# Will this change to a Trainium2 kernel pass its check?

The kernel runs 3 model parts in a row (dcn, ernie, nllbd) on the 8 cores of one Trainium2 chip. It is written with Tile and Bass and kept as a source tree under src/, which a build step joins into one file. The check builds it, runs it in the instruction-level simulator with the race detector on, and compares the outputs with a reference. The source before the change passes.

## The change

~~~diff
--- a/src/plan.py
+++ b/src/plan.py
@@ -8,13 +8,13 @@
     ("dcn.in", 0, 8), ("dcn.c0", 8, 13), ("dcn.d1", 12, 22), ("dcn.c1", 21, 27), ("dcn.d2", 26, 36),
     ("dcn.d3", 35, 40), ("dcn.c2", 39, 52), ("ernie.norm", 51, 63), ("ernie.qkv.a", 60, 69),
     ("ernie.attn.a", 66, 82), ("ernie.o.a", 79, 98), ("ernie.up.a", 96, 106), ("ernie.down.a", 103, 125),
-    ("ernie.out.a", 122, 127), ("nllbd.in", 124, 138), ("nllbd.qkv", 135, 140), ("nllbd.attn", 137, 150),
-    ("nllbd.o", 147, 155), ("nllbd.cq", 152, 161), ("nllbd.cattn", 158, 169), ("nllbd.co", 166, 174),
-    ("nllbd.up", 171, 187), ("nllbd.down", 184, 189), ("nllbd.out", 186, 217), ("end", 214, 217),
+    ("ernie.out.a", 122, 127), ("nllbd.in", 124, 138), ("nllbd.qkv", 135, 140), ("nllbd.attn", 137, 151),
+    ("nllbd.o", 148, 156), ("nllbd.cq", 153, 162), ("nllbd.cattn", 159, 170), ("nllbd.co", 167, 175),
+    ("nllbd.up", 172, 189), ("nllbd.down", 186, 191), ("nllbd.out", 188, 207), ("end", 204, 207),
 ]
 FILL = [
-    ("ernie.qkv.b", 69, 90), ("ernie.attn.b", 87, 120), ("nllbd.mem", 117, 143), ("ernie.o.b", 140, 180),
-    ("ernie.up.b", 178, 197), ("ernie.down.b", 194, 213), ("ernie.out.b", 210, 217), ("end.fill", 214, 217),
+    ("ernie.qkv.b", 69, 90), ("ernie.attn.b", 87, 120), ("nllbd.mem", 117, 143), ("ernie.o.b", 140, 162),
+    ("ernie.up.b", 159, 185), ("ernie.down.b", 182, 203), ("ernie.out.b", 200, 207), ("end.fill", 204, 207),
 ]
 STAGES = [Stage(*s) for s in LONG] + [Stage(*s, fills=True) for s in FILL]
 FIRST, LAST = "dcn.in", "end"
~~~

## Review

The diff alters the LONG and FILL stage tables in src/plan.py, moving boundaries of nllbd stages from nllbd.attn on, of end, of ernie.o.b and of later fill stages. This look asks which code in the same file consumes the start and end numbers.

~~~text
$ cat -n src/plan.py | sed -n '1,70p'
1	from dataclasses import replace
2	from src.common import consts
3	from src.common.arena import Stage
4	from src.dcn import plan as dcn
5	from src.ernie import plan as ernie
6	from src.nllbd import plan as nllbd
7	LONG = [
8	    ("dcn.in", 0, 8), ("dcn.c0", 8, 13), ("dcn.d1", 12, 22), ("dcn.c1", 21, 27), ("dcn.d2", 26, 36),
9	    ("dcn.d3", 35, 40), ("dcn.c2", 39, 52), ("ernie.norm", 51, 63), ("ernie.qkv.a", 60, 69),
10	    ("ernie.attn.a", 66, 82), ("ernie.o.a", 79, 98), ("ernie.up.a", 96, 106), ("ernie.down.a", 103, 125),
11	    ("ernie.out.a", 122, 127), ("nllbd.in", 124, 138), ("nllbd.qkv", 135, 140), ("nllbd.attn", 137, 150),
12	    ("nllbd.o", 147, 155), ("nllbd.cq", 152, 161), ("nllbd.cattn", 158, 169), ("nllbd.co", 166, 174),
13	    ("nllbd.up", 171, 187), ("nllbd.down", 184, 189), ("nllbd.out", 186, 217), ("end", 214, 217),
14	]
15	FILL = [
16	    ("ernie.qkv.b", 69, 90), ("ernie.attn.b", 87, 120), ("nllbd.mem", 117, 143), ("ernie.o.b", 140, 180),
17	    ("ernie.up.b", 178, 197), ("ernie.down.b", 194, 213), ("ernie.out.b", 210, 217), ("end.fill", 214, 217),
18	]
19	STAGES = [Stage(*s) for s in LONG] + [Stage(*s, fills=True) for s in FILL]
20	FIRST, LAST = "dcn.in", "end"
21	GROUPS = [*dcn.GROUPS, *ernie.GROUPS, *nllbd.GROUPS]
22	LANDING = "dcn.in"
23	LANDINGS = [s.name for s in (*dcn.landings(LANDING), *ernie.landings(LANDING), *nllbd.landings(LANDING))]
24	def slots():
25	    shared = [*consts.slots(FIRST, LAST, "ernie.qkv.b"), *(slot for group in GROUPS for slot in group.slots())]
26	    return shared + dcn.slots() + dcn.landings(LANDING) + ernie.slots() + ernie.landings(LANDING) + nllbd.slots() + nllbd.landings(LANDING)
27	def loads():
28	    d, e, n = dcn.loads(), ernie.loads(), nllbd.loads()
29	    held = lambda event, *groups: [replace(load, after=event) for group in groups for load in group]
30	    return [
31	        *d["c0"], *d["cols"],
32	        *held("dcn.x", d["d1"][:1]), *d["d1"][1:], *d["c1"], *d["d2"], *d["d3"], *d["rows"], *d["c2"],
33	        *e["cols"], *e["rope"], *e["heads"], *n["vectors"][:1], *e["out"][:2],
34	        *held("ernie.hT.a", e["out"][2:], n["vectors"][1:]),
35	        *held("ernie.mix.a", e["up"]),
36	        *held("ernie.h2T.a", e["down"], n["memory"], n["narrow"]),
37	        *held("nllbd.in", n["own"], n["mlp"][:1]),
38	        *held("nllbd.mix.own", n["cross"], n["mlp"][1:]),
39	    ]
~~~

The file showed that each tuple becomes a Stage from src.common.arena, with fills=True for FILL, and that slots come from consts and from the dcn, ernie and nllbd plans. This look, following that import, asks how src/common/arena.py turns stage numbers into placements and lifetimes.

~~~text
$ cat -n src/common/arena.py | sed -n '1,80p'
1	from dataclasses import dataclass
2	from src.common.dims import BANK, BANKS, P, size_of
3	ALIGN = 32
4	MARGIN = 10.0
5	OVERLAP = 4.0
6	@dataclass(frozen=True)
7	class Stage:
8	    name: str
9	    start: float
10	    end: float
11	    fills: bool = False
12	@dataclass(frozen=True)
13	class Slot:
14	    name: str
15	    shape: tuple
16	    dtype: object
17	    born: str
18	    dies: str
19	    copies: int = 1
20	    @property
21	    def stride(self) -> int:
22	        n = size_of(self.dtype)
23	        for d in self.shape[1:]:
24	            n *= d
25	        return -(-n // ALIGN) * ALIGN
26	    @property
27	    def nbytes(self) -> int:
28	        return self.stride * self.copies
29	def place(slots: list[Slot], stages: list[Stage]) -> tuple[dict[str, int], int]:
30	    at = {s.name: (i, s) for i, s in enumerate(stages)}
31	    life = {}
32	    for s in slots:
33	        (a, born), (b, dies) = at[s.born], at[s.dies]
34	        assert s.name not in life and born.start <= dies.end, s.name
35	        life[s.name] = (a, born, b, dies)
36	    def before(x, y) -> bool:
37	        (_, _, end, dies), (start, born, _, _) = x, y
38	        if dies.fills == born.fills:
39	            return end < start and dies.end <= born.start + OVERLAP
40	        return dies.end + MARGIN <= born.start
41	    def apart(x, y) -> bool:
42	        return before(x, y) or before(y, x)
43	    done: list[tuple[int, int, tuple]] = []
44	    offsets = {}
45	    for slot in sorted(slots, key=lambda s: (-s.nbytes, life[s.name][0], life[s.name][2])):
46	        mine = life[slot.name]
47	        busy = sorted((lo, hi) for lo, hi, other in done if not apart(mine, other))
48	        start = 0
49	        for lo, hi in busy:
50	            if start + slot.nbytes <= lo:
51	                break
52	            start = max(start, hi)
53	        offsets[slot.name] = start
54	        done.append((start, start + slot.nbytes, mine))
55	    return offsets, max(hi for _, hi, _ in done)
56	class Ring:
57	    def __init__(self, arena: "Arena", first: int, count: int):
58	        assert first + count <= BANKS
59	        self.arena, self.first, self.count, self.turn = arena, first, count, 0
60	    def next(self, shape, dtype, name: str = "ps"):
61	        nbytes = size_of(dtype)
62	        for d in shape[1:]:
63	            nbytes *= d
64	        wide = -(-nbytes // BANK)
65	        if self.turn % self.count + wide > self.count:
66	            self.turn = 0
67	        bank = self.first + self.turn % self.count
68	        self.turn = (self.turn + wide) % self.count
69	        return self.arena.bank(bank, shape, dtype, name)
70	class Arena:
71	    def __init__(self, sbuf, psum, slots: list[Slot], stages: list[Stage], limit: int):
72	        self.sbuf, self.psum = sbuf, psum
73	        self.slots = {s.name: s for s in slots}
74	        self.offsets, self.total = place(slots, stages)
75	        assert self.total <= limit, f"the plan takes {self.total} bytes of a partition, {limit} are there"
76	        self.tiles: dict[tuple[str, int], object] = {}
77	    def sb(self, name: str, copy: int = 0):
78	        slot = self.slots[name]
79	        copy %= slot.copies
80	        if (name, copy) not in self.tiles:
~~~

Lines 36-40 showed that a fill and a long slot may share bytes when one ends at least MARGIN 10 before the other begins. New pairs: nllbd.mem 143+10=153 against nllbd.cq 153 (formerly 152), and ernie.o.b 162+10=172 against nllbd.up 172 (formerly 180+10 against 171). Two hazards follow: the order of byte reuse and the total limit. What do tiles from sb carry in the rest of Arena?

~~~text
$ cat -n src/common/arena.py | sed -n '77,140p'
77	    def sb(self, name: str, copy: int = 0):
78	        slot = self.slots[name]
79	        copy %= slot.copies
80	        if (name, copy) not in self.tiles:
81	            offset = self.offsets[name] + copy * slot.stride
82	            tile = self.sbuf.tile(list(slot.shape), slot.dtype, offset=offset, name=f"{name.replace('.', '_')}_{copy}")
83	            self.tiles[name, copy] = tile
84	        return self.tiles[name, copy]
85	    def bank(self, bank: int, shape, dtype, name: str):
86	        assert shape[0] <= P
87	        return self.psum.tile(list(shape), dtype, offset=bank * BANK, name=name)
88	    def ring(self, first: int, count: int) -> Ring:
89	        return Ring(self, first, count)
~~~

The arena read showed placement depends on the stages at which slots are born and die. This look, from the stage names in the diff, asks which slots in src are born or die at ernie.o.b, nllbd.mem, nllbd.cq, nllbd.up, nllbd.down or nllbd.out.

~~~text
$ grep -rnE '\.o\.b|nllbd\.mem|nllbd\.cq|nllbd\.up|nllbd\.down|nllbd\.out|\.(start|end)\b' src
src/ernie/plan.py:50:        *(Slot(f"ernie.wo.{i}", (P, ALL_HEADS // 4, D), BF16, "dcn.c2" if i < 2 else "ernie.norm", "ernie.o.b") for i in range(4)),
src/ernie/plan.py:58:        Slot("ernie.y0T", (P, KD, MINE), BF16, "ernie.norm", "ernie.o.b"),
src/nllbd/plan.py:7:    Group("nllbd.turned", "turned", {f"nllbd_b_{n}": P for n in ("q", "k", "cq", "ck")}, "dcn.in", "ernie.norm", "nllbd.cq"),
src/nllbd/plan.py:9:        "nllbd.direct", "direct", {**{f"nllbd_{v}_{n}": D for n in "acm" for v in "gb"}, "nllbd_b_up": HIDDEN}, "ernie.qkv.a", "ernie.up.a", "nllbd.up"
src/nllbd/plan.py:11:    Group("nllbd.rows", "row", {"nllbd_b_cv": P, "nllbd_b_v": P, "nllbd_b_o": D, "nllbd_b_co": D, "nllbd_b_down": P}, "ernie.qkv.a", "", "nllbd.down"),
src/nllbd/plan.py:19:        Slot("nllbd.wup", (P, KD, HIDDEN), BF16, "nllbd.in", "nllbd.up"),
src/nllbd/plan.py:20:        Slot("nllbd.wd", (P, CORES, KH, P), BF16, "nllbd.o", "nllbd.down"),
src/nllbd/plan.py:21:        Slot("nllbd.mem", (P, MEM_BLOCKS, D), BF16, "ernie.up.a", "nllbd.mem"),
src/nllbd/plan.py:22:        Slot("nllbd.memT", (P, KD, MEMORY), BF16, "nllbd.mem", "nllbd.mem"),
src/nllbd/plan.py:23:        Slot("nllbd.ckT", (P, MEMORY), BF16, "nllbd.mem", "nllbd.cattn"),
src/nllbd/plan.py:24:        Slot("nllbd.cv", (P, MEM_BLOCKS, P), BF16, "nllbd.mem", "nllbd.cattn"),
src/nllbd/plan.py:25:        Slot("nllbd.x", (TOKENS, D), F32, "nllbd.o", "nllbd.out"),
src/nllbd/plan.py:26:        Slot("nllbd.stat", (TOKENS, 2, 6), F32, "nllbd.in", "nllbd.up"),
src/nllbd/plan.py:27:        Slot("nllbd.mv", (TOKENS, 2), F32, "nllbd.in", "nllbd.up"),
src/nllbd/plan.py:28:        Slot("nllbd.rstd", (TOKENS, 1), F32, "nllbd.in", "nllbd.up"),
src/nllbd/plan.py:29:        Slot("nllbd.h", (TOKENS, D), BF16, "nllbd.in", "nllbd.up"),
src/nllbd/plan.py:30:        Slot("nllbd.hT", (P, KD, TOKENS), BF16, "nllbd.in", "nllbd.up"),
src/nllbd/plan.py:38:        Slot("nllbd.hidT", (P, KH, TOKENS), BF16, "nllbd.up", "nllbd.up"),
src/nllbd/plan.py:39:        Slot("nllbd.last", (TOKENS, P), BF16, "nllbd.down", "nllbd.out"),
src/nllbd/plan.py:40:        Slot("nllbd.y", (TOKENS, D), BF16, "nllbd.out", "nllbd.out"),
src/nllbd/plan.py:47:        Slot("nllbd.hid.all", (P, CORES, KH, TOKENS), BF16, born, "nllbd.down"),
src/nllbd/plan.py:48:        Slot("nllbd.last.all", (TOKENS, CORES, P), BF16, born, "nllbd.out"),
src/nllbd/plan.py:54:    memory = [runs("nllbd.wck", "nllbd_w_ck"), runs("nllbd.wcv", "nllbd_w_cv"), whole("nllbd.mem", mem)]
src/nllbd/memory.py:5:    nc, mem, memT = kit.nc, kit.sb("nllbd.mem"), kit.sb("nllbd.memT")
src/schedule.py:55:    y1 = outputs.Output(kit, "out1.a", 1, A.cols.start, A.count, kit.sb("ernie.y.a")[:])
src/schedule.py:97:    yield from stage("nllbd.cq", narrow.norm(kit, high, kit.sb("nllbd.x"), "c"))
src/schedule.py:105:    yield from stage("nllbd.up", narrow.norm(kit, high, kit.sb("nllbd.x"), "m"))
src/schedule.py:112:    yield from stage("nllbd.down", nllbd_mlp.down(kit, high))
src/schedule.py:113:    yield from stage("nllbd.out", nllbd_leave.send(kit))
src/schedule.py:126:    yield from stage("nllbd.mem", memory.run(kit, low), light=True)
src/schedule.py:128:    yield from stage("ernie.o.b", oproj.run(kit, most, B))
src/schedule.py:136:    last = [outputs.Output(kit, f"out1.b{j}", 1, B.cols.start + 128 * j, 1, kit.sb("ernie.y.b")[16 * j : 16 * j + 16, :]) for j in range(B.count)]
src/common/arena.py:34:        assert s.name not in life and born.start <= dies.end, s.name
src/common/arena.py:39:            return end < start and dies.end <= born.start + OVERLAP
src/common/arena.py:40:        return dies.end + MARGIN <= born.start
src/common/norms.py:18:    ps = ring.next((P, tokens.stop - tokens.start), F32)
src/plan.py:12:    ("nllbd.o", 147, 155), ("nllbd.cq", 152, 161), ("nllbd.cattn", 158, 169), ("nllbd.co", 166, 174),
src/plan.py:13:    ("nllbd.up", 171, 187), ("nllbd.down", 184, 189), ("nllbd.out", 186, 217), ("end", 214, 217),
src/plan.py:16:    ("ernie.qkv.b", 69, 90), ("ernie.attn.b", 87, 120), ("nllbd.mem", 117, 143), ("ernie.o.b", 140, 180),
~~~

The Arena read showed sb gives a fixed-offset tile. The grep listed the dying slots: ernie.wo.0-3 and ernie.y0T at ernie.o.b, nllbd.mem and nllbd.memT at nllbd.mem; nllbd.hidT is born at nllbd.up, nllbd.last at nllbd.down, nllbd.y at nllbd.out. This look, from the src/schedule.py hits, asks in what order stages of both lists are issued.

~~~text
$ cat -n src/schedule.py | sed -n '62,141p'
62	        scale_rows(kit, kit.sb(f"ernie.{name}"), 8, "ernie_g_a", kit.nc.scalar.mul)
63	    rope.tables(kit, kit.ring(2, 2))
64	    kit.vec.turn("nllbd.turned", kit.ring(7, 1))
65	    yield 2.0, 0.0
66	    yield from landed("ernie.hT.all.a")
67	    kit.net.window(12.0)
68	    yield from stage("ernie.qkv.a", qkv.run(kit, kit.ring(4, 4), A))
69	    yield from stage("ernie.attn.a", attention.attend(kit, A, kit.ring(4, 2), kit.ring(6, 1), kit.ring(7, 1)))
70	    y0.send(1)
71	    yield from landed("ernie.mix.in.a", 9.5)
72	    kit.net.window(8.0)
73	    yield from stage("ernie.o.a", oproj.run(kit, high, A))
74	    y0.send(2)
75	    for name in ("wg", "wu"):
76	        scale_rows(kit, kit.sb(f"ernie.{name}"), 8, "ernie_g_m", kit.nc.vector.tensor_scalar_mul)
77	    kit.vec.cast("nllbd.direct")
78	    yield from landed("ernie.h2T.all.a", 9.5)
79	    kit.net.window(12.0)
80	    yield from stage("ernie.up.a", mlp.up(kit, high, A))
81	    yield from stage("ernie.down.a", mlp.down(kit, high, A))
82	    y0.own()
83	    yield from landed("ernie.part.in.a", 16.0)
84	    yield from stage("ernie.out.a", ernie_leave.run(kit, high, A))
85	    yield from stage("nllbd.in", nllbd_enter.run(kit))
86	    y0.send(2)
87	    yield from landed("nllbd.in", 3.0)
88	    kit.net.window(13.0)
89	    yield 0.0, 1.5
90	    yield from narrow.norm(kit, high, kit.sb("nllbd.in"), "a")
91	    yield from stage("nllbd.qkv", narrow.qkv(kit, high))
92	    yield from stage("nllbd.attn", attend.own(kit, high))
93	    y0.send(2)
94	    yield from landed("nllbd.mix.own", 9.0)
95	    kit.net.window(18.0)
96	    yield from stage("nllbd.o", residual.run(kit, high, "o", kit.sb("nllbd.in")))
97	    yield from stage("nllbd.cq", narrow.norm(kit, high, kit.sb("nllbd.x"), "c"))
98	    yield from narrow.cross_q(kit, high)
99	    yield from stage("nllbd.cattn", attend.cross(kit, high))
100	    y0.send(1)
101	    y1.send(1)
102	    yield from landed("nllbd.mix.cross", 4.0)
103	    kit.net.window(14.0)
104	    yield from stage("nllbd.co", residual.run(kit, high, "co", kit.sb("nllbd.x")))
105	    yield from stage("nllbd.up", narrow.norm(kit, high, kit.sb("nllbd.x"), "m"))
106	    yield from nllbd_mlp.up(kit, high)
107	    y0.finish()
108	    y1.own()
109	    y1.finish()
110	    yield from landed("nllbd.hid.all", 6.0)
111	    kit.net.window(99.0)
112	    yield from stage("nllbd.down", nllbd_mlp.down(kit, high))
113	    yield from stage("nllbd.out", nllbd_leave.send(kit))
114	    yield from landed("nllbd.last.all", 6.0)
115	    nllbd_leave.finish(kit)
116	def filling_chain(kit):
117	    low, most, landed = kit.ring(0, 4), kit.ring(0, 5), kit.net.landed
118	    def stage(name: str, chain, light: bool = False):
119	        kit.fill.light = light
120	        yield 0.0, 0.0
121	        kit.enter(name)
122	        yield from chain
123	    yield from landed("ernie.hT.all.b")
124	    yield from stage("ernie.qkv.b", qkv.run(kit, low, B))
125	    yield from stage("ernie.attn.b", attention.attend(kit, B, kit.ring(0, 4), kit.ring(4, 1), kit.ring(5, 1)))
126	    yield from stage("nllbd.mem", memory.run(kit, low), light=True)
127	    yield from landed("ernie.mix.in.b")
128	    yield from stage("ernie.o.b", oproj.run(kit, most, B))
129	    kit.fill.light = True
130	    yield from landed("ernie.h2T.all.b")
131	    yield from stage("ernie.up.b", mlp.up(kit, most, B), light=True)
132	    yield from stage("ernie.down.b", mlp.down(kit, most, B), light=True)
133	    yield from landed("ernie.part.in.b")
134	    yield from stage("ernie.out.b", ernie_leave.run(kit, most, B))
135	    kit.enter("end.fill")
136	    last = [outputs.Output(kit, f"out1.b{j}", 1, B.cols.start + 128 * j, 1, kit.sb("ernie.y.b")[16 * j : 16 * j + 16, :]) for j in range(B.count)]
137	    for do in (outputs.Output.send, outputs.Output.own, outputs.Output.finish):
138	        for part in last:
139	            do(part)
~~~

The stage-name grep pointed to the slots of src/nllbd/plan.py. This look asks which slots are born at nllbd.cq through nllbd.out, including slots made by helpers whose stage names the grep could not match.

~~~text
$ cat -n src/nllbd/plan.py | sed -n '1,70p'
1	from src.common.arena import Slot
2	from src.common.dims import BF16, CORES, D, F32, KD, P
3	from src.common.stream import blocks, runs, whole
4	from src.common.vectors import Group
5	from src.nllbd.config import ALL_HIDDEN, HEADS, HIDDEN, MEM_BLOCKS, MEMORY, TOKENS
6	GROUPS = [
7	    Group("nllbd.turned", "turned", {f"nllbd_b_{n}": P for n in ("q", "k", "cq", "ck")}, "dcn.in", "ernie.norm", "nllbd.cq"),
8	    Group(
9	        "nllbd.direct", "direct", {**{f"nllbd_{v}_{n}": D for n in "acm" for v in "gb"}, "nllbd_b_up": HIDDEN}, "ernie.qkv.a", "ernie.up.a", "nllbd.up"
10	    ),
11	    Group("nllbd.rows", "row", {"nllbd_b_cv": P, "nllbd_b_v": P, "nllbd_b_o": D, "nllbd_b_co": D, "nllbd_b_down": P}, "ernie.qkv.a", "", "nllbd.down"),
12	]
13	KH = HIDDEN // P
14	def slots() -> list[Slot]:
15	    narrow = {"wq": "qkv", "wk": "qkv", "wv": "qkv", "wcq": "cq", "wck": "mem", "wcv": "mem"}
16	    return [Slot(f"nllbd.{n}", (P, KD, P), BF16, "ernie.o.a" if last != "mem" else "ernie.up.a", f"nllbd.{last}") for n, last in narrow.items()] + [
17	        Slot("nllbd.wo", (P, KD, D), BF16, "nllbd.in", "nllbd.o"),
18	        Slot("nllbd.wco", (P, KD, D), BF16, "nllbd.o", "nllbd.co"),
19	        Slot("nllbd.wup", (P, KD, HIDDEN), BF16, "nllbd.in", "nllbd.up"),
20	        Slot("nllbd.wd", (P, CORES, KH, P), BF16, "nllbd.o", "nllbd.down"),
21	        Slot("nllbd.mem", (P, MEM_BLOCKS, D), BF16, "ernie.up.a", "nllbd.mem"),
22	        Slot("nllbd.memT", (P, KD, MEMORY), BF16, "nllbd.mem", "nllbd.mem"),
23	        Slot("nllbd.ckT", (P, MEMORY), BF16, "nllbd.mem", "nllbd.cattn"),
24	        Slot("nllbd.cv", (P, MEM_BLOCKS, P), BF16, "nllbd.mem", "nllbd.cattn"),
25	        Slot("nllbd.x", (TOKENS, D), F32, "nllbd.o", "nllbd.out"),
26	        Slot("nllbd.stat", (TOKENS, 2, 6), F32, "nllbd.in", "nllbd.up"),
27	        Slot("nllbd.mv", (TOKENS, 2), F32, "nllbd.in", "nllbd.up"),
28	        Slot("nllbd.rstd", (TOKENS, 1), F32, "nllbd.in", "nllbd.up"),
29	        Slot("nllbd.h", (TOKENS, D), BF16, "nllbd.in", "nllbd.up"),
30	        Slot("nllbd.hT", (P, KD, TOKENS), BF16, "nllbd.in", "nllbd.up"),
31	        Slot("nllbd.qT", (P, TOKENS), BF16, "nllbd.qkv", "nllbd.cattn"),
32	        Slot("nllbd.kT", (P, TOKENS), BF16, "nllbd.qkv", "nllbd.attn"),
33	        Slot("nllbd.v", (TOKENS, P), BF16, "nllbd.qkv", "nllbd.attn"),
34	        Slot("nllbd.p", (TOKENS, HEADS, MEMORY), BF16, "nllbd.attn", "nllbd.cattn"),
35	        Slot("nllbd.pT", (P, HEADS, MEM_BLOCKS, TOKENS), BF16, "nllbd.attn", "nllbd.cattn"),
36	        Slot("nllbd.sm", (TOKENS, 3, HEADS), F32, "nllbd.attn", "nllbd.cattn"),
37	        Slot("nllbd.mix", (P, TOKENS), BF16, "nllbd.attn", "nllbd.cattn"),
38	        Slot("nllbd.hidT", (P, KH, TOKENS), BF16, "nllbd.up", "nllbd.up"),
39	        Slot("nllbd.last", (TOKENS, P), BF16, "nllbd.down", "nllbd.out"),
40	        Slot("nllbd.y", (TOKENS, D), BF16, "nllbd.out", "nllbd.out"),
41	    ]
42	def landings(born: str) -> list[Slot]:
43	    return [
44	        Slot("nllbd.in", (P, D), BF16, born, "nllbd.o"),
45	        Slot("nllbd.mix.own", (P, CORES, TOKENS), BF16, born, "nllbd.o"),
46	        Slot("nllbd.mix.cross", (P, CORES, TOKENS), BF16, born, "nllbd.co"),
47	        Slot("nllbd.hid.all", (P, CORES, KH, TOKENS), BF16, born, "nllbd.down"),
48	        Slot("nllbd.last.all", (TOKENS, CORES, P), BF16, born, "nllbd.out"),
49	    ]
50	def loads():
51	    wd = lambda kit: kit.ins["nllbd_w_down"].rearrange("(r p c) n -> p r c n", p=P, c=KH)
52	    mem = lambda kit: kit.ins["nllbd_mem"].rearrange("(b p) d -> p b d", p=P)
53	    assert ALL_HIDDEN == CORES * HIDDEN
54	    memory = [runs("nllbd.wck", "nllbd_w_ck"), runs("nllbd.wcv", "nllbd_w_cv"), whole("nllbd.mem", mem)]
55	    narrow = [runs(f"nllbd.w{n}", f"nllbd_w_{n}") for n in ("q", "k", "v", "cq")]
56	    return {
57	        "vectors": [g.load() for g in GROUPS],
58	        "memory": memory,
59	        "narrow": narrow,
60	        "own": [blocks("nllbd.wo", "nllbd_w_o", KD, 0, D)],
61	        "cross": [blocks("nllbd.wco", "nllbd_w_co", KD, 0, D)],
62	        "mlp": [runs("nllbd.wup", "nllbd_w_up"), whole("nllbd.wd", wd)],
63	    }
~~~

The stage-name grep also pointed to src/ernie/plan.py lines 50 and 58, slots that die at ernie.o.b. This look asks for the complete list of ernie slots with births, deaths and shapes, including those whose death is a computed name.

~~~text
$ cat -n src/ernie/plan.py | sed -n '1,80p'
1	from src.common.arena import Slot
2	from src.common.dims import BF16, CORES, D, F32, HALF, KD, P
3	from src.common.stream import blocks
4	from src.common.vectors import Group
5	from src.ernie import rope
6	from src.ernie.config import A, ALL_HEADS, B, BLOCKS, HEADS, HIDDEN, MINE, TOKENS
7	GROUPS = [Group("ernie.cols", "turned", {"ernie_g_a": D, "ernie_g_m": D}, "dcn.in", "ernie.norm", "ernie.o.a")]
8	KH = HIDDEN // P
9	def chunk_slots(c) -> list[Slot]:
10	    at = lambda name: f"ernie.{name}.{c.name}"
11	    return [
12	        Slot(at("hT"), (P, KD, c.share), BF16, "ernie.norm", "ernie.norm"),
13	        Slot(at("raw"), (P, c.tokens), BF16, at("qkv"), at("qkv"), copies=3),
14	        Slot(at("rope"), (P, c.tokens), BF16, at("qkv"), at("qkv"), copies=4),
15	        Slot(at("vT"), (P, c.tokens), BF16, at("qkv"), at("qkv")),
16	        Slot(at("p"), (P, 1, TOKENS) if c.fills else (P, HEADS, c.tokens), BF16, at("attn"), at("attn"), copies=4 if c.fills else 2),
17	        Slot(at("pT"), (P, c.first + c.count, HEADS, P), BF16, at("attn"), at("attn"), copies=2),
18	        Slot(at("sm"), (P, 3, HEADS), F32, at("attn"), at("attn"), copies=4),
19	        Slot(at("mix"), (P, CORES, HEADS, c.share), BF16, at("attn"), at("attn")),
20	        Slot(at("x1T"), (P, KD, c.share), F32, at("o"), at("out")),
21	        Slot(at("sq"), (P, KD, c.share), BF16, at("o"), at("o")),
22	        Slot(at("ms"), (c.share, 1), F32, at("o"), at("o")),
23	        Slot(at("diag"), (c.share, c.share), F32, at("o"), at("o")),
24	        Slot(at("rstd"), (P, c.share), F32, at("o"), at("o")),
25	        Slot(at("h2T"), (P, KD, c.share), BF16, at("o"), at("o")),
26	        Slot(at("th"), (P, c.tokens), F32, at("up"), at("up"), copies=2),
27	        Slot(at("act"), (P, c.tokens), F32, at("up"), at("up"), copies=2),
28	        Slot(at("hidT"), (P, KH, c.tokens), BF16, at("up"), at("down")),
29	        Slot(at("part"), (P, CORES, KD, c.share), BF16, at("down"), at("down")),
30	        Slot(at("yT"), (P, KD, c.share), BF16, at("out"), at("out")),
31	        Slot(at("y"), (c.share, D), BF16, at("out"), "end" if c is A else "end.fill"),
32	    ]
33	def landings(born: str) -> list[Slot]:
34	    out = []
35	    for c in (A, B):
36	        at = lambda name: f"ernie.{name}.{c.name}"
37	        out += [
38	            Slot(at("hT.all"), (P, CORES, KD, c.share), BF16, born, at("qkv")),
39	            Slot(at("mix.in"), (P, CORES, HEADS, c.share), BF16, born, at("o")),
40	            Slot(at("h2T.all"), (P, CORES, KD, c.share), BF16, born, at("up")),
41	            Slot(at("part.in"), (P, CORES, KD, c.share), BF16, born, at("out")),
42	        ]
43	    return out
44	def slots() -> list[Slot]:
45	    qkv, attn, last = "ernie.qkv.b", "ernie.attn.b", "ernie.down.b"
46	    return chunk_slots(A) + chunk_slots(B) + [
47	        Slot("ernie.wq", (P, KD, HEADS * P), BF16, "dcn.in", qkv),
48	        Slot("ernie.wk", (P, KD, P), BF16, "dcn.in", qkv),
49	        Slot("ernie.wv", (P, KD, P), BF16, "dcn.in", qkv),
50	        *(Slot(f"ernie.wo.{i}", (P, ALL_HEADS // 4, D), BF16, "dcn.c2" if i < 2 else "ernie.norm", "ernie.o.b") for i in range(4)),
51	        Slot("ernie.wg", (P, KD, HIDDEN), BF16, "dcn.c2", "ernie.up.b"),
52	        Slot("ernie.wu", (P, KD, HIDDEN), BF16, "dcn.c2", "ernie.up.b"),
53	        Slot("ernie.wd", (P, KH, D), BF16, "dcn.c2", last),
54	        Slot("ernie.cs", (P, 2, BLOCKS, 64), BF16, "dcn.in", "ernie.norm"),
55	        Slot("ernie.cs2", (P, 2, BLOCKS, 64, 2), BF16, "ernie.norm", "ernie.norm"),
56	        Slot("ernie.cosT", (P, TOKENS), BF16, "ernie.norm", qkv),
57	        Slot("ernie.sinT", (P, TOKENS), BF16, "ernie.norm", qkv),
58	        Slot("ernie.y0T", (P, KD, MINE), BF16, "ernie.norm", "ernie.o.b"),
59	        Slot("ernie.junk", (P, HALF), BF16, "dcn.c2", "dcn.c2"),
60	        Slot("ernie.ss", (P, 2), F32, "dcn.c2", "ernie.norm"),
61	        Slot("ernie.diag", (P, MINE), F32, "ernie.norm", "ernie.norm"),
62	        Slot("ernie.rstd", (P, MINE), F32, "ernie.norm", "ernie.norm"),
63	        Slot("ernie.qT", (P, HEADS, TOKENS), BF16, "ernie.qkv.a", attn),
64	        Slot("ernie.kT", (P, TOKENS), BF16, "ernie.qkv.a", attn),
65	        Slot("ernie.v", (P, BLOCKS, P), BF16, "ernie.qkv.a", attn),
66	    ]
67	def loads():
68	    heads = [blocks("ernie.wq", "ernie_w_q", KD, 0, HEADS * P), blocks("ernie.wk", "ernie_w_k", KD, 0, P), blocks("ernie.wv", "ernie_w_v", KD, 0, P)]
69	    return {
70	        "cols": [g.load() for g in GROUPS],
71	        "rope": [rope.load()],
72	        "heads": heads,
73	        "out": [blocks(f"ernie.wo.{i}", "ernie_w_o", ALL_HEADS // 4, 0, D, row=i * 4 * P) for i in range(4)],
74	        "up": [blocks("ernie.wg", "ernie_w_gate", KD, 0, HIDDEN), blocks("ernie.wu", "ernie_w_up", KD, 0, HIDDEN)],
75	        "down": [blocks("ernie.wd", "ernie_w_down", KH, 0, D)],
76	    }
~~~

These lines showed hidT, last and y as the slots of src/nllbd/plan.py born at or after nllbd.up, and wo.0-3, y0T, mix.in.b, sq, ms, diag, rstd and h2T of chunk B as slots dying at ernie.o.b. From kit.enter and kit.fill in src/schedule.py, this look asks where entering is defined, and where limit and dims are set.

~~~text
$ grep -rnE 'filling_chain|def enter|\bFill\b|place\(|Arena\(|STAGES|LONG|limit|light|^(A|B|D|KD|P|HALF|MINE|TOKENS|HIDDEN|ALL_HIDDEN|HEADS|ALL_HEADS|CORES|BLOCKS|MEM_BLOCKS|MEMORY|BANKS?)\b.*=' src
src/ernie/config.py:2:BLOCKS = 6
src/ernie/config.py:4:MINE = BLOCKS * SHARE
src/ernie/config.py:5:TOKENS = 128 * BLOCKS
src/ernie/config.py:6:HEADS = 2
src/ernie/config.py:8:ALL_HEADS = 16
src/ernie/config.py:9:HIDDEN = 384
src/ernie/config.py:30:A, B = Chunk("a", 0, 2, False), Chunk("b", 2, 4, True)
src/nllbd/config.py:1:TOKENS = 96
src/nllbd/config.py:2:MEMORY = 384
src/nllbd/config.py:3:MEM_BLOCKS = 3
src/nllbd/config.py:4:HEADS = 2
src/nllbd/config.py:6:HIDDEN = 512
src/nllbd/config.py:7:ALL_HIDDEN = 4096
src/schedule.py:6:from src.common.weave import Fill, weave
src/schedule.py:20:        kit = Kit(tc, ins, outs, sbuf, psum, plan.STAGES, plan.slots(), plan.loads())
src/schedule.py:26:            kit.fill = Fill(kit.clock, filling_chain(kit))
src/schedule.py:116:def filling_chain(kit):
src/schedule.py:118:    def stage(name: str, chain, light: bool = False):
src/schedule.py:119:        kit.fill.light = light
src/schedule.py:126:    yield from stage("nllbd.mem", memory.run(kit, low), light=True)
src/schedule.py:129:    kit.fill.light = True
src/schedule.py:131:    yield from stage("ernie.up.b", mlp.up(kit, most, B), light=True)
src/schedule.py:132:    yield from stage("ernie.down.b", mlp.down(kit, most, B), light=True)
src/dcn/config.py:1:TOKENS = 128
src/dcn/config.py:3:BLOCKS = 8
src/dcn/config.py:4:HIDDEN = 1024
src/common/kit.py:15:        self.arena = Arena(sbuf, psum, slots, stages, SBUF_LIMIT)
src/common/kit.py:25:    def enter(self, stage: str) -> None:
src/common/outputs.py:6:    return kit.nc.dram_tensor(name.replace(".", "_"), [blocks, CORES, SHARE, D], BF16)[:, :, :, :]
src/common/arena.py:29:def place(slots: list[Slot], stages: list[Stage]) -> tuple[dict[str, int], int]:
src/common/arena.py:71:    def __init__(self, sbuf, psum, slots: list[Slot], stages: list[Stage], limit: int):
src/common/arena.py:74:        self.offsets, self.total = place(slots, stages)
src/common/arena.py:75:        assert self.total <= limit, f"the plan takes {self.total} bytes of a partition, {limit} are there"
src/common/arena.py:82:            tile = self.sbuf.tile(list(slot.shape), slot.dtype, offset=offset, name=f"{name.replace('.', '_')}_{copy}")
src/common/dims.py:2:P = 128
src/common/dims.py:3:CORES = 8
src/common/dims.py:5:D = 1024
src/common/dims.py:6:KD = D // P
src/common/dims.py:7:BANK = 2048
src/common/dims.py:8:BANKS = 8
(56 lines in all)
~~~

The grep gave D 1024, KD 8, nllbd TOKENS 96, ernie TOKENS 768, and placed Kit.enter at src/common/kit.py line 25 and the passing of SBUF_LIMIT to Arena at line 15. This look, from those hits, asks whether entering a stage orders accesses or only records them.

~~~text
$ cat -n src/common/kit.py | sed -n '1,70p'
1	from src.common.arena import Arena
2	from src.common.stream import Stream
3	from src.common.weave import Clock
4	SBUF_LIMIT = 207 * 1024
5	def whole(tensor):
6	    return tensor[tuple(slice(None) for _ in tensor.shape)]
7	class Kit:
8	    def __init__(self, tc, ins, outs, sbuf, psum, stages, slots, loads):
9	        self.tc, self.nc = tc, tc.nc
10	        self.ins = {name: whole(t) for name, t in ins.items()}
11	        self.outs = [whole(t) for t in outs]
12	        self.stages = {s.name for s in stages}
13	        self.entered: set[str] = set()
14	        self.clock, self.long_done = Clock(), False
15	        self.arena = Arena(sbuf, psum, slots, stages, SBUF_LIMIT)
16	        self.stream = Stream(self, loads)
17	        self.sb, self.ring = self.arena.sb, self.arena.ring
18	        self.log: list[tuple[str, float]] = []
19	        self.rank = self.tc.nc.sync.partition_id()
20	        self.parity = self.rank % 2
21	        self.parity_dve = self.tc.nc.vector.partition_id() % 2
22	        self.fill = None
23	        self.net = None
24	        self.vec = None
25	    def enter(self, stage: str) -> None:
26	        assert stage in self.stages, stage
27	        self.entered.add(stage)
28	        self.log.append((stage, self.clock.now))
29	        self.stream.pump()
30	    def end_long(self) -> None:
31	        self.long_done = True
32	    def born(self, slot: str) -> bool:
33	        return self.arena.slots[slot].born in self.entered
34	    def event(self, name: str, inst=None) -> None:
35	        self.stream.event(name, inst)
~~~

Kit.enter lines 25-29 check the stage's name, record it and pump the load stream, and use no number of the table; SBUF_LIMIT is 207*1024. This look, from the import in src/schedule.py line 6, asks how the clock decides which chain's instructions are emitted next.

~~~text
$ cat -n src/common/weave.py | sed -n '1,80p'
1	class Clock:
2	    def __init__(self):
3	        self.now = 0.0
4	    def until(self, when: float, share: float = 0.0):
5	        yield 0.0, max(0.0, when - self.now), share
6	REST = 2.5
7	LEAST = 1.8
8	class Fill:
9	    def __init__(self, clock: Clock, chain):
10	        self.clock, self.chain, self.light, self.ready = clock, chain, False, 0.0
11	    def spend(self, budget: float, end: float, only_light: bool) -> None:
12	        while budget > 0.0 and self.ready < max(end, self.clock.now + 0.1) and not (only_light and not self.light):
13	            self.clock.now = max(self.clock.now, self.ready)
14	            unit = next(self.chain, None)
15	            if unit is None:
16	                return
17	            busy, gap, *network = unit
18	            if network:
19	                self.ready = self.clock.now + gap
20	            else:
21	                budget -= busy + gap
22	                self.clock.now += busy + gap
23	def weave(clock: Clock, long, fill: Fill, warm, at_end) -> None:
24	    for busy, gap, *share in long:
25	        clock.now += busy
26	        end = clock.now + gap
27	        if share:
28	            fill.spend(share[0], end, False)
29	        elif gap >= LEAST:
30	            fill.spend(gap, end, True)
31	        warm(end - clock.now - REST)
32	        clock.now = max(clock.now, end)
33	    at_end()
34	    fill.spend(1e9, 1e9, False)
~~~

Hazards left: ernie.o.b slots now permitted to share with nllbd.hidT, last and y; and the total, since up.b slots lose reuse against attn, o and cq, and down.b slots against co. From the import in src/plan.py line 4, this look asks what src/dcn/plan.py frees before the late stages.

~~~text
$ cat -n src/dcn/plan.py | sed -n '1,70p'
1	from concourse import bass
2	from src.common.arena import Slot
3	from src.common.dims import BF16, D, F32, HALF, KD, P
4	from src.common.stream import Load, whole
5	from src.common.vectors import Group
6	from src.dcn.config import HIDDEN, OWN, TOKENS, WHO
7	KO, KH = OWN // P, HIDDEN // P
8	GROUPS = [
9	    Group("dcn.cols", "turned", {"dcn_b_c0": OWN, "dcn_b_d1": HIDDEN, "dcn_b_c1": OWN, "dcn_b_d2": OWN}, "dcn.in", "dcn.in", "dcn.d2"),
10	    Group("dcn.rows", "row", dict.fromkeys(("dcn_b_c2", "dcn_b_n", "dcn_b_d3"), D), "dcn.in", "", "dcn.c2"),
11	]
12	WEIGHTS = {"c0": (KD, OWN, "c0"), "d1": (KD, HIDDEN, "d1"), "c1": (KD, OWN, "c1"), "d2": (2 * KH, OWN, "d2"), "c2": (KD, D, "c2"), "d3": (KO, D, "d3")}
13	def pieces(name: str) -> list[tuple[str, int, int]]:
14	    k_tiles, columns, _ = WEIGHTS[name]
15	    if name == "d3":
16	        return [(f"dcn.d3.{i}", 0, i * HALF) for i in range(2)]
17	    return [(f"dcn.{name}.{i}", k, c) for i, (k, c) in enumerate((k, c) for k in range(0, k_tiles, KD) for c in range(0, columns, HALF))]
18	def slots() -> list[Slot]:
19	    out = []
20	    for name, (k_tiles, _, stage) in WEIGHTS.items():
21	        out += [Slot(slot, (P, min(k_tiles, KD), HALF), BF16, "dcn.in", f"dcn.{stage}") for slot, _, _ in pieces(name)]
22	    return out + [
23	        Slot("dcn.x", (P, D), BF16, "dcn.in", "dcn.c2"),
24	        Slot("dcn.x.other", (P, D), BF16, "dcn.in", "dcn.in"),
25	        Slot("dcn.xT", (P, WHO, KD, TOKENS), BF16, "dcn.in", "dcn.d1"),
26	        Slot("dcn.firstT", (P, WHO, KO, TOKENS), BF16, "dcn.in", "dcn.c1"),
27	        Slot("dcn.x1T", (P, WHO, KO, TOKENS), BF16, "dcn.c0", "dcn.c1"),
28	        Slot("dcn.x2T", (P, WHO, KO, TOKENS), BF16, "dcn.c1", "dcn.c2"),
29	        Slot("dcn.part", (P, 2, WHO, TOKENS), F32, "dcn.c0", "dcn.c1", copies=2),
30	        Slot("dcn.h1T", (P, WHO, KH, TOKENS), BF16, "dcn.d1", "dcn.d2"),
31	        Slot("dcn.h2T", (P, WHO, KO, TOKENS), BF16, "dcn.d2", "dcn.d3"),
32	        Slot("dcn.sum.out", (P, D), BF16, "dcn.d3", "dcn.c2"),
33	        Slot("dcn.x3", (P, D), F32, "dcn.c2", "dcn.c2"),
34	        Slot("dcn.gain", (P, D), BF16, "dcn.d1", "dcn.c2"),
35	        Slot("dcn.stat", (P, 2, 6), F32, "dcn.c2", "dcn.c2"),
36	        Slot("dcn.mv", (P, 2), F32, "dcn.c2", "dcn.c2"),
37	        Slot("dcn.rstd", (P, 1), F32, "dcn.c2", "dcn.c2"),
38	        Slot("dcn.y", (P, D), BF16, "dcn.c2", "end"),
39	    ]
40	def landings(born: str) -> list[Slot]:
41	    return [
42	        Slot("dcn.x1T.other", (P, WHO, KO, TOKENS), BF16, born, "dcn.c1"),
43	        Slot("dcn.h1T.other", (P, WHO, KH, TOKENS), BF16, born, "dcn.d2"),
44	        Slot("dcn.x2T.other", (P, KO, TOKENS), BF16, born, "dcn.c2"),
45	        Slot("dcn.sum.in", (P, D), BF16, born, "dcn.c2"),
46	    ]
47	def _piece(name: str, slot: str, first_k: int, column: int) -> Load:
48	    k_tiles = WEIGHTS[name][0]
49	    def rows(half: int):
50	        def source(kit):
51	            cols = kit.ins[f"dcn_w_{name}"][:, column : column + HALF]
52	            if name in ("c0", "d1", "d3"):
53	                return cols.rearrange("(k p) n -> p k n", p=P)
54	            which = kit.parity if half == 0 else 1 - kit.parity
55	            halves = cols.rearrange("(h k p) n -> p h k n", h=2, p=P)
56	            return halves[:, bass.ds(which, 1), :, :].rearrange("p h k n -> p (h k) n")
57	        return source
58	    if name not in ("c1", "c2"):
59	        return whole(slot, rows(first_k // KD))
60	    half = k_tiles // 2
61	    return Load(slot, tuple((lambda tile, h=h: tile[:, h * half : (h + 1) * half, :], rows(h)) for h in range(2)))
62	def loads() -> dict[str, list[Load]]:
63	    gain = whole("dcn.gain", lambda kit: kit.ins["dcn_g_n"].partition_broadcast(P))
64	    out = {"cols": [GROUPS[0].load()], "rows": [GROUPS[1].load(), gain]}
65	    return out | {name: [_piece(name, *piece) for piece in pieces(name)] for name in WEIGHTS}
~~~

These lines showed that dcn slots, apart from dcn.y, die by dcn.c2, freeing that area for late slots; the total itself they did not give. Whether ernie.o.b is emitted ahead of nllbd.up also remains. Following oproj.run in src/schedule.py line 128, this look asks what it yields and which ending slots it touches.

~~~text
$ cat -n src/ernie/oproj.py | sed -n '1,70p'
1	from src.common.dims import ALU, F32, KD, P
2	from src.common.mm import in_units
3	from src.common.norms import end_mean_square, mean_square, spread
4	from src.ernie.config import ALL_HEADS, EPS, HEADS
5	def run(kit, ring, c):
6	    at = lambda name: kit.sb(f"ernie.{name}.{c.name}")
7	    nc, mix, x1T, h2T, rstd = kit.nc, at("mix.in"), at("x1T"), at("h2T"), at("rstd")
8	    wo = [kit.sb(f"ernie.wo.{i}") for i in range(4)]
9	    ps = ring.next((P, KD, c.share), F32)
10	    for n in range(KD):
11	        pairs = [(wo[i // 4][:, i % 4, n * P : (n + 1) * P], mix[:, i // HEADS, i % HEADS, :]) for i in range(ALL_HEADS)]
12	        landed = (lambda inst: kit.event(f"ernie.mix.{c.name}", inst)) if n == 0 else None
13	        yield from in_units(nc, ps[:, n, :], pairs, max(c.share, 54), started=landed)
14	    nc.vector.tensor_tensor(out=x1T[:], in0=ps[:], in1=kit.sb("ernie.y0T")[:, :, c.mine], op=ALU.add)
15	    yield 0.0, 1.2
16	    ps = ring.next((c.share, 1), F32)
17	    mean_square(kit, ps[:], x1T[:], at("sq")[:])
18	    end_mean_square(kit, at("ms")[:], ps[:], EPS)
19	    yield 0.3, 1.2
20	    yield from spread(kit, ring, at("ms")[:], at("diag")[:], rstd[:], slice(0, c.share))
21	    nc.vector.tensor_tensor(out=h2T[:], in0=x1T[:], in1=rstd[:].unsqueeze(1).broadcast_to([P, KD, c.share]), op=ALU.mult)
22	    kit.net.gather(f"ernie.h2T.all.{c.name}", h2T[:], "R p k t -> S p R k t", fill=c.fills)
~~~

The look answered that ernie.o.b yields KD 8 groups of 16 pairs, then 1.2, then 0.3 with 1.2, then spread, and ends with a gather reading h2T; the total in clock time is not shown. The exact arena total and the tracking of overlapping tiles in lib were left open. Does the check of the changed kernel pass?

## Verdict

1. The change moves numbers in LONG and FILL. Kit.enter (kit.py 25-29) and weave.py 10-32 take no time from them, so the emission order stays; place (arena.py 36-48) alters the sharing of bytes.
2. Order hazard: slots dying at ernie.o.b formerly needed 180+10 and now need 162+10=172, which meets nllbd.up at 172. The newly permitted partners are nllbd.hidT, nllbd.last and nllbd.y (nllbd/plan.py 38-40) against wo.0-3, y0T, mix.in.b, sq, ms, diag, rstd and h2T of chunk B. nllbd.mem 143+10=153 meets nllbd.cq, where the slots read show no birth.
3. ernie.o.b is not light; the arguments 9.0 of mix.own and 4.0 of mix.cross, likely shares that it may spend, stand ahead of nllbd.up (schedule.py 94-105). Its yields likely fit there. The total was not computed, so this is open but weighed low. The gather's read of h2T likely gets its wait from Tile; that code was not read.
4. Memory hazard: up.b, down.b and out.b slots lose reuse of later LONG slots. They may still follow wo.0-3, 4 times 8192 bytes, because same-kind overlap is 162-159=3, within 4. The dead dcn slots bar no late slot from their bytes either. The exact total against 207*1024 is open; an overflow is unlikely.
5. The order risk weighs most and likely comes out safe.

Forecast: passes.

## The check

~~~text
tile_stack_dcn_ernie_nllbd.py: 40 modules, 1482 lines
Relative error of output 0 in the simulator: 3.303e-03
Relative error of output 1 in the simulator: 4.631e-03
Relative error of output 2 in the simulator: 5.717e-03
1 passed
~~~

## What the pass rests on

The check passed, with relative errors of 3.303e-03, 4.631e-03 and 5.717e-03, so the new plan fits the limit and no race was reported. It did not show how overlapping tiles are ordered. From the sbuf.tile call with offset in src/common/arena.py line 82, this look asks where the library treats overlapping fixed-offset tiles.

~~~text
$ grep -rnE 'offset.*overlap|overlap.*(tile|offset|range)|waiting for tile slot|potentially conflicting' lib/concourse
(library or docs, not printed)
~~~

The other open point is when a weight load is started. From kit.stream.pump and kit.born in src/common/kit.py lines 29-33, this look asks which lines of src start a load after its event and stage, and where the pool behind sbuf is made.

~~~text
$ grep -rnE 'def pump|\.born\(|\.after\b|def event|tile_pool|sbuf\s*=|as sbuf|sbuf,|kit\.event\(|dma_start' src
src/ernie/mlp.py:12:            landed = (lambda inst: kit.event(f"ernie.h2T.{c.name}", inst)) if m == i == 0 else None
src/ernie/qkv.py:16:        landed = (lambda inst: kit.event(f"ernie.hT.{c.name}", inst)) if i == 0 else None
src/ernie/oproj.py:12:        landed = (lambda inst: kit.event(f"ernie.mix.{c.name}", inst)) if n == 0 else None
src/nllbd/leave.py:8:    nc.sync.dma_start(out=kit.outs[2], in_=y[:])
src/nllbd/enter.py:7:    kit.event("nllbd.in", bn(kit, kit.sb("nllbd.in"), TOKENS, "nllbd", 0))
src/nllbd/residual.py:14:            kit.event("nllbd.mix.own", first)
src/schedule.py:19:    with tc.sbuf_pool(name="sbuf", bufs=1) as sbuf, tc.psum_pool(name="psum", bufs=1) as psum, tc.manual_schedule():
src/schedule.py:20:        kit = Kit(tc, ins, outs, sbuf, psum, plan.STAGES, plan.slots(), plan.loads())
src/dcn/enter.py:9:    nc.sync.dma_start(out=kit.sb("dcn.x")[:], in_=x[:, bass.ds(pid * SHARE, SHARE), :])
src/dcn/enter.py:11:    last = nc.scalar.dma_start(out=kit.sb("dcn.x.other")[:], in_=x[:, bass.ds(other * SHARE, SHARE), :])
src/dcn/enter.py:12:    kit.event("dcn.x", last)
src/common/kit.py:8:    def __init__(self, tc, ins, outs, sbuf, psum, stages, slots, loads):
src/common/kit.py:15:        self.arena = Arena(sbuf, psum, slots, stages, SBUF_LIMIT)
src/common/kit.py:34:    def event(self, name: str, inst=None) -> None:
src/common/outputs.py:17:        self.kit.nc.sync.dma_start(out=self.out[:, 0], in_=self.rows)
src/common/outputs.py:24:                kit.nc.sync.dma_start(out=self.out[:, 1:], in_=land[:, 1:])
src/common/arena.py:71:    def __init__(self, sbuf, psum, slots: list[Slot], stages: list[Stage], limit: int):
src/common/arena.py:72:        self.sbuf, self.psum = sbuf, psum
src/common/stream.py:16:    def pump(self) -> None:
src/common/stream.py:20:            if not kit.born(load.slot) or (load.after and load.after not in self.seen):
src/common/stream.py:31:                kit.nc.sync.dma_start(out=out, in_=src).then_inc(sem, 16)
src/common/stream.py:33:        if load.after and self.seen[load.after]:
src/common/stream.py:35:            kit.tc.add_manual_dep(section, self.seen[load.after], sync, reason="load held back for an exchange")
src/common/stream.py:36:    def event(self, name: str, inst=None) -> None:
~~~

The second grep placed the starting of loads at src/common/stream.py lines 16-36, the nllbd.in event at src/nllbd/enter.py line 7. The first grep pointed to lib/concourse/tile_autobufs.py, lines 3614 and 3659, as lines on overlapping tiles or address ranges. This look, at the former, asks what is refused there.

~~~text
$ cat -n lib/concourse/tile_autobufs.py | sed -n '3575,3654p'
(library or docs, not printed)
~~~

The same two greps left the load stream open. From the hits at src/common/stream.py lines 16-36, this look asks in what order loads are issued, and whether one load that waits holds up those behind it.

~~~text
$ cat -n src/common/stream.py | sed -n '1,60p'
1	from dataclasses import dataclass
2	from concourse import mybir
3	from src.common.dims import spans
4	RING = 12
5	PACKET = 1 << 18
6	@dataclass(frozen=True)
7	class Load:
8	    slot: str
9	    parts: tuple
10	    after: str = ""
11	class Stream:
12	    def __init__(self, kit, loads: list[Load]):
13	        self.kit, self.waiting, self.count = kit, list(loads), 0
14	        self.sems = [kit.tc.alloc_semaphore(f"stream{i}") for i in range(RING)]
15	        self.seen: dict[str, object] = {}
16	    def pump(self) -> None:
17	        kit = self.kit
18	        while self.waiting:
19	            load = self.waiting[0]
20	            if not kit.born(load.slot) or (load.after and load.after not in self.seen):
21	                return
22	            self.waiting.pop(0)
23	            self.issue(load)
24	    def issue(self, load: Load) -> None:
25	        kit, tile, sem = self.kit, self.kit.sb(load.slot), self.sems[self.count % RING]
26	        self.count += 1
27	        parts = [(part(tile), source(kit)) for part, source in load.parts]
28	        parts = [piece for out, src in parts for piece in packets(out, src)]
29	        with kit.tc.tile_critical(name=load.slot.replace(".", "_"), done={(sem, 16 * len(parts)): [tile]}):
30	            for out, src in parts:
31	                kit.nc.sync.dma_start(out=out, in_=src).then_inc(sem, 16)
32	            section = kit.tc.active_crit_inst
33	        if load.after and self.seen[load.after]:
34	            sync = mybir.DependencyInfo(mybir.DependencyClass.Sync, mybir.DependencyReason.DATA)
35	            kit.tc.add_manual_dep(section, self.seen[load.after], sync, reason="load held back for an exchange")
36	    def event(self, name: str, inst=None) -> None:
37	        self.seen[name] = inst.ins.name if inst is not None else ""
38	        self.pump()
39	def packets(out, src) -> list:
40	    if out.shape[0] != 128 or len(out.shape) < 3:
41	        return [(out, src)]
42	    step = max(1, PACKET * out.shape[1] // out.nbytes())
43	    return [(out[:, a : a + n], src[:, a : a + n]) for a, n in spans(out.shape[1], step)]
44	def whole(slot: str, source, after: str = "") -> Load:
45	    return Load(slot, ((lambda tile: tile[:], source),), after)
46	def blocks(slot: str, name: str, k_tiles: int, first: int, width: int, row: int = 0) -> Load:
47	    def source(kit):
48	        rows = kit.ins[name][row : row + k_tiles * 128, first : first + width]
49	        return rows.rearrange("(k p) n -> p k n", p=128)
50	    return whole(slot, source)
51	def runs(slot: str, name: str) -> Load:
52	    return whole(slot, lambda kit: kit.ins[name].rearrange("(p k) n -> p k n", p=128))
~~~

The autobufs lines refuse a tile placed on bytes that a live tile holds, and derive for the pack of one space an order of later writers behind the earlier release; whether they serve fixed offsets was not shown. src/common/stream.py issues loads strictly in list order. From src/schedule.py line 19, this look asks what docs says of manual_schedule and tiles with a fixed offset.

~~~text
$ grep -rnE 'manual_schedule|offset=|tile slot|overlap.*(offset|tile)|waits? (for|on) .*release|releas.*(offset|same bytes|overlap)' docs
(library or docs, not printed)
~~~

The docs search pointed to docs/trainium-docs/programming-models/02-tile.md: line 48 says that tiles placed by offset may overlap, and that Tile holds the first write of a tile until the last use of those tiles that were written before it on the same bytes; line 184 says that under a manual schedule Tile goes on adding the waits required by the data. Does ending wo.0-3 at ernie.qkv.b, with ernie.o.b still reading them, close a cycle of waits?

The declared death of ernie.wo.0-3 at ernie.o.b, whose end the change moved to 162, keeps other tiles off their bytes until oproj.py lines 8-13 have read them for chunk B. With the death at ernie.qkv.b, place may set ernie.p.b or ernie.pT.b, born at ernie.attn.b, on those bytes, likely on wo.2. Their first write then waits for the release of wo, which follows ernie.o.b, while ernie.o.b waits for the mix that ernie.attn.b makes: likely a cycle at the build.

~~~diff
--- a/src/ernie/plan.py
+++ b/src/ernie/plan.py
@@ -47,7 +47,7 @@
         Slot("ernie.wq", (P, KD, HEADS * P), BF16, "dcn.in", qkv),
         Slot("ernie.wk", (P, KD, P), BF16, "dcn.in", qkv),
         Slot("ernie.wv", (P, KD, P), BF16, "dcn.in", qkv),
-        *(Slot(f"ernie.wo.{i}", (P, ALL_HEADS // 4, D), BF16, "dcn.c2" if i < 2 else "ernie.norm", "ernie.o.b") for i in range(4)),
+        *(Slot(f"ernie.wo.{i}", (P, ALL_HEADS // 4, D), BF16, "dcn.c2" if i < 2 else "ernie.norm", "ernie.qkv.b") for i in range(4)),
         Slot("ernie.wg", (P, KD, HIDDEN), BF16, "dcn.c2", "ernie.up.b"),
         Slot("ernie.wu", (P, KD, HIDDEN), BF16, "dcn.c2", "ernie.up.b"),
         Slot("ernie.wd", (P, KH, D), BF16, "dcn.c2", last),
~~~

Deadlock at the build: Tile's scheduler likely reports a wait for a tile slot or a release, with a tile of ernie.attn.b or nllbd.wo waiting for an ernie.wo tile that ernie.o.b still has to read.

~~~text
tile_stack_dcn_ernie_nllbd.py: 40 modules, 1482 lines
E   concourse.bass_interp.DeadlockException: Deadlock detected!
E   Tile ernie_sm_b_0_5655 (needed by I-5656, InstTensorReduce from src/common/softmax.py:5) is waiting for a slot of tag 'offset=30720 bytes=32 bufs=1 align_bytes=32' of pool 'sbuf' (bufs=1); live tiles on the bytes of that tag's free slots: ernie_wo_3_0_3902.
E   If tiles on the same bytes must be live at the same time, give one of them other bytes, for example with offset= or a larger ring window.
Core 0 deadlocked waiting for tile slot ernie_sm_b_0_5655 (space=SB, bytes=4096, tag=Some("offset=30720 bytes=32 bufs=1 align_bytes=32_sbuf_95")) in I-5656
(cores stuck: [0]; every core's waits and its program are in check.log)
1 failed
~~~

## Why

Kit.enter and weave.py take no number from LONG or FILL; place in src/common/arena.py uses the numbers to decide which slots may share bytes. With ernie.o.b ending at 162, 162+10 meets nllbd.up at 172, so slots dying at ernie.o.b may now share with nllbd.hidT, nllbd.last and nllbd.y. The check passed, but no run shows whether they do share, nor isolates the new numbers. The second run bears out the part a declared death plays: with ernie.wo.0-3 dying at ernie.qkv.b, the build deadlocked. ernie_sm_b_0, of ernie.attn.b, waited for bytes on which ernie_wo_3_0 was live, and ernie.o.b, which follows ernie.attn.b in filling_chain, reads ernie.wo. In these runs the kernel held with ernie.wo.0-3 declared live through ernie.o.b, and failed with the earlier declared death.

Read before the verdict: src/plan.py:1-70, src/common/arena.py:1-80, src/common/arena.py:77-140, src/schedule.py:62-141, src/nllbd/plan.py:1-70, src/ernie/plan.py:1-80, src/common/kit.py:1-70, src/common/weave.py:1-80, src/dcn/plan.py:1-70, src/ernie/oproj.py:1-70.
